# Will this change to a Trainium2 kernel pass its check?

The kernel runs 3 model parts in a row (internvit, dcn, santa) on the 8 cores of one Trainium2 chip. It is written with Tile and Bass and kept as a source tree under src/, which a build step joins into one file. The check builds it, runs it in the instruction-level simulator with the race detector on, and compares the outputs with a reference. The source before the change passes.

## The change

~~~diff
--- a/src/dcn/first.py
+++ b/src/dcn/first.py
@@ -21,10 +21,10 @@
 def deep(env, ring):
     for m in (0, 1):
         ps = columns(env, "dcn_wd1", m, ring)
-        evac.relu(env.nc, "act", env.sb["dcn_hid1"][:, m], ps[:], env.vectors.col("dcn_b_d1", m))
+        evac.relu(env.nc, "act", env.sb["dcn_hid1"][:, :, 64 * m : 64 * m + 64], ps[:], env.vectors.col("dcn_b_d1", m))
 def cross(env, ring):
     nc, sb = env.nc, env.sb
     for m in (0, 1):
         ps = columns(env, "dcn_wc0", m, ring)
-        nc.vector.scalar_tensor_tensor(sb["dcn_x1"][:, m], ps[:], sb["dcn_bc0p1"][:, m : m + 1], sb["dcn_own"][:, m], ALU.add, ALU.mult)
+        nc.vector.scalar_tensor_tensor(sb["dcn_x1"][:, :, 64 * m : 64 * m + 64], ps[:], sb["dcn_bc0p1"][:, m : m + 1], sb["dcn_own"][:, m], ALU.add, ALU.mult)
 
--- a/src/dcn/plan.py
+++ b/src/dcn/plan.py
@@ -5,10 +5,10 @@
         Buf("dcn_bc0p1", [128, 2], F32, "load", "dcn_first"),
         Buf("dcn_xT", [128, 8, 8, 64], BF16, "iv_proj1", "dcn_first"),
         Buf("dcn_own", [128, 2, 8, 64], BF16, "dcn_first", "dcn_first"),
-        Buf("dcn_hid1", [128, 2, 8, 64], BF16, "dcn_first", "dcn_deep3"),
-        Buf("dcn_hid1r", [128, 8, 2, 64], BF16, "iv_proj1", "dcn_deep2"),
-        Buf("dcn_x1", [128, 2, 8, 64], BF16, "dcn_first", "dcn_deep3"),
-        Buf("dcn_x1r", [128, 8, 2, 64], BF16, "iv_proj1", "dcn_cross1"),
+        Buf("dcn_hid1", [128, 8, 128], BF16, "dcn_first", "dcn_deep3"),
+        Buf("dcn_hid1r", [128, 8, 128], BF16, "iv_proj1", "dcn_deep2"),
+        Buf("dcn_x1", [128, 8, 128], BF16, "dcn_first", "dcn_deep3"),
+        Buf("dcn_x1r", [128, 8, 128], BF16, "iv_proj1", "dcn_cross1"),
         Buf("dcn_hid2", [128, 8, 64], BF16, "dcn_deep2", "dcn_deep3"),
         Buf("dcn_x2", [128, 16, 64], BF16, "dcn_cross1", "dcn_join"),
         Buf("dcn_c", [128, 16, 64], BF16, "dcn_cross1", "sa_norm"),
--- a/src/dcn/rest.py
+++ b/src/dcn/rest.py
@@ -11,21 +11,21 @@
     if m == 0:
         env.order.mark(weight, first)
 def deep2(env, ring):
-    x = [env.sb["dcn_hid1r"][:, r, j, :] for r in range(8) for j in (0, 1)]
+    x = [env.sb["dcn_hid1r"][:, r, 64 * j : 64 * j + 64] for r in range(8) for j in (0, 1)]
     ps = ring.next([128, 8, OWN])
     for m in range(8):
         chunk(env, ps[:, m, :], "dcn_wd2", x, ["dcn_b_d2"], m)
     env.nc.scalar.activation(env.sb["dcn_hid2"][:], ps[:], ACT.Relu)
 def cross1(env, ring, small):
     nc, sb = env.nc, env.sb
-    x = [sb["dcn_x1r"][:, r, j, :] for r in range(8) for j in (0, 1)]
+    x = [sb["dcn_x1r"][:, r, 64 * j : 64 * j + 64] for r in range(8) for j in (0, 1)]
     for g in (0, 1):
         ps = ring.next([128, 8, OWN])
         for m in range(8):
             chunk(env, ps[:, m, :], "dcn_wc1", x, ["dcn_b_c1"], 8 * g + m)
         x2 = sb["dcn_x2"][:, 8 * g : 8 * g + 8, :]
         nc.vector.tensor_mul(x2, ps[:], sb["iv_yT0"][:])
-        nc.vector.tensor_add(x2, x2, sb["dcn_x1r"][:, 4 * g : 4 * g + 4].rearrange("p r j t -> p (r j) t"))
+        nc.vector.tensor_add(x2, x2, sb["dcn_x1r"][:, 4 * g : 4 * g + 4].rearrange("p r (j t) -> p (r j) t", t=OWN))
     x2, inv, c, sq = (sb[f"dcn_{n}"][:] for n in ("x2", "inv", "c", "sq"))
     columns = ColumnNorm(env, x2, small.next([128, 2, OWN]), inv, c, sq, EPS)
     columns.mean()
--- a/src/internvit/front.py
+++ b/src/internvit/front.py
@@ -1,5 +1,5 @@
 from src.internvit import fold, norm_in, proj, qkv
-from src.internvit.scores import Attention
+from src.internvit.scores import TICKS, Attention
 class Project:
     def __init__(self, env, half, ring):
         self.env, self.half, self.ring = env, half, ring
@@ -12,45 +12,56 @@
         self.norm.scale()
         sb, half = self.env.sb, self.half
         self.env.exchange.gather(sb[f"iv_h2all{half}"][:], sb[f"iv_h2{half}"][:], "R p c t -> S p R c t")
+def vectors(env, ring):
+    for page in (0, 1):
+        env.vectors.turn(page, ring)
+    proj.scaled_biases(env)
+    fold.bias(env, ring)
+    fold.gain(env)
 def keys_and_values(env):
-    turns, mms = env.banks.ring(2, 3, 4, 5), env.banks.ring(6, 7)
+    turns, mms = env.banks.ring(4, 5, 6, 7), env.banks.ring(2, 3)
     units = Attention(env)
+    units.plain = env.banks.ring(0, 1)
     norm_in.normalize(env, 0)
     pairs = norm_in.turn_rows(env, turns)
     norm_in.spread(env, 0, pairs)
     norm_in.normalize(env, 1)
     qkv.keys_queries(env, 0, mms)
     pairs = norm_in.turn_rows(env, turns)
-    values = qkv.Values(env, 0, mms)
-    values.multiply()
-    values.store()
+    for i in (0, 1):
+        units.row_maxima(0, i, 0)
+    first = qkv.Values(env, 0, mms)
+    first.multiply()
+    first.store()
     norm_in.spread(env, 1, pairs)
-    for i in (0, 1):
-        units.row_maxima(0, i, (0,))
+    for i in (2, 3):
+        units.row_maxima(0, i, 0)
+    vectors(env, mms)
     qkv.keys_queries(env, 1, mms)
-    for i in (2, 3):
-        units.row_maxima(0, i, (0,))
-    return units, qkv.Values(env, 1, mms)
-def attention(env, units, values, preparations):
+    for i in range(4):
+        units.row_maxima(1, i, 0)
+    second = qkv.Values(env, 1, mms)
+    for i in range(4):
+        units.row_maxima(0, i, 1)
+        second.multiply((i,))
+    units.plain = env.banks.ring(0, 1, 2, 3)
+    units.begin()
+    second.store()
+    return units
+def attention(env, units):
     sb = env.sb
-    env.stream.enter("iv_attend0", depth=8)
-    units.begin()
     first = Project(env, 0, units.plain)
     steps = {
-        0: [lambda: values.multiply((0, 1))],
-        1: [lambda: values.multiply((2, 3)), values.store],
-        2: [lambda: env.vectors.turn(0, units.plain), lambda: env.vectors.turn(1, units.plain)],
-        3: [lambda: proj.scaled_biases(env), lambda: fold.bias(env, units.plain), lambda: fold.gain(env)],
-        9: [lambda: env.exchange.scatter(sb["iv_mixr0"][:], sb["iv_mixT"][:, 0])],
-        10: [lambda: proj.residual(env, 0, units.plain)],
-        12: [first.project],
-        13: [lambda: proj.residual(env, 1, units.plain)],
-        14: [first.center],
-        15: [first.send],
+        17: [lambda: env.exchange.scatter(sb["iv_mixr0"][:], sb["iv_mixT"][:, 0])],
+        19: [lambda: proj.residual(env, 0, units.plain)],
+        22: [lambda: proj.residual(env, 1, units.plain)],
+        25: [first.project],
+        28: [first.center],
+        30: [first.send],
     }
-    for k in range(16):
-        units.slot(k)
-        for step in preparations.get(k, []) + steps.get(k, []):
+    for k in range(TICKS):
+        units.tick(k)
+        for step in steps.get(k, []):
             step()
     units.finish()
     env.exchange.scatter(sb["iv_mixr1"][:], sb["iv_mixT"][:, 1])
--- a/src/internvit/plan.py
+++ b/src/internvit/plan.py
@@ -8,11 +8,11 @@
         Buf("iv_stats", [128, 8, 2, 6], F32, "iv_norm", "iv_norm"),
         Buf("iv_mv", [128, 8, 2], F32, "iv_norm", "iv_norm"),
         Buf("iv_rstd", [128, 8, 2], F32, "iv_norm", "iv_norm"),
-        Buf("iv_hT", [128, 8, 1024], BF16, "iv_norm", "iv_attend0"),
+        Buf("iv_hT", [128, 8, 1024], BF16, "iv_norm", "iv_norm"),
         Buf("iv_wq", [128, 8, 128], BF16, "load", "iv_norm"),
         Buf("iv_wk", [128, 8, 128], BF16, "load", "iv_norm"),
-        Buf("iv_wv", [128, 8, 128], BF16, "load", "iv_attend0"),
-        Buf("iv_bv", [128, 128], BF16, "load", "iv_attend0"),
+        Buf("iv_wv", [128, 8, 128], BF16, "load", "iv_norm"),
+        Buf("iv_bv", [128, 128], BF16, "load", "iv_norm"),
         Buf("iv_early_raw", [128, 18], BF16, "load", "iv_norm"),
         Buf("iv_early", [128, 18], F32, "load", "iv_norm"),
         Buf("iv_v", [128, 8, 256], BF16, "load", "iv_proj0"),
@@ -20,18 +20,18 @@
         Buf("iv_own", [64, 2, 1024], BF16, "load", "iv_proj0"),
         Buf("iv_lsb_a", [128, 8], F32, "load", "iv_proj1"),
         Buf("iv_lsb_m", [128, 8], F32, "load", "iv_proj1"),
-        Buf("iv_bm", [128, 8], BF16, "iv_attend0", "iv_proj0"),
-        Buf("iv_bup", [128, 4], F32, "iv_attend0", "iv_up1"),
+        Buf("iv_bm", [128, 8], BF16, "iv_norm", "iv_norm"),
+        Buf("iv_bup", [128, 4], F32, "iv_norm", "iv_up1"),
     ]
+    out += [Buf("iv_inv", [128, 2, 512], F32, "iv_attend0", "iv_proj0")]
+    out += [Buf(f"iv_pt{i}", [128, 512], BF16, "iv_attend0", "iv_proj0") for i in range(4)]
     out += [Buf(f"iv_tops{u}", [128, 4, 2], F32, "load", "iv_proj0") for u in range(4)]
     out += [Buf(f"iv_x{t}", [128, 1024], BF16, "load", "iv_norm") for t in range(8)]
     for h in (0, 1):
         out += [
             Buf(f"iv_q{h}", [128, 1024], BF16, "load", "iv_proj0"),
             Buf(f"iv_k{h}", [128, 1024], BF16, "load", "iv_proj0"),
-            Buf(f"iv_pt{h}", [128, 8, 512], BF16, "iv_attend0", "iv_proj0"),
             Buf(f"iv_max{h}", [128, 4, 65], BF16, "load", "iv_proj0"),
-            Buf(f"iv_inv{h}", [128, 2, 512], F32, "iv_attend0", "iv_proj0"),
         ]
     proj, up, down, finish = (("iv_proj0", "iv_proj1"), ("iv_up0", "iv_up1"), ("iv_down0", "iv_down1"), ("iv_finish0", "sa_norm"))
     normed = ("iv_proj0", "iv_down0")
--- a/src/internvit/scores.py
+++ b/src/internvit/scores.py
@@ -2,19 +2,19 @@
 from src.common.tokens import CUTS, pick
 from src.internvit.config import SCALE
 UNITS = [(0, 0), (0, 1), (1, 0), (1, 1)]
-MAXIMA = {0: [(1, 1), (1, 2)], 1: [(1, 3)], 2: [(2, 0), (2, 1)], 3: [(2, 2)], 4: [(2, 3)], 5: [(3, 0)], 6: [(3, 1)], 7: [(3, 2)], 8: [(3, 3)]}
-LEAST = {1: 1, 5: 2, 9: 3}
-SHIFT = {2: 1, 6: 2, 10: 3}
-DIVIDE = {5: 0, 9: 1, 13: 2}
+TICKS = 8 * len(UNITS)
+MAXIMA = {i: (1, i, 1) for i in range(4)}
+MAXIMA.update({4 + i: (2, i // 2, i % 2) for i in range(8)})
+MAXIMA.update({12 + i: (3, i // 2, i % 2) for i in range(8)})
+LEAST = {4: 1, 12: 2, 20: 3}
+SHIFT = {5: 1, 13: 2, 21: 3}
+DIVIDE = {9: 0, 17: 1, 25: 2}
 class Attention:
     def __init__(self, env):
         self.env, self.nc, self.sb = env, env.nc, env.sb
-        self.plain, self.shifted, self.mixed = env.banks.ring(0, 1), env.banks.ring(2, 4), env.banks.ring(6, 7)
+        self.plain, self.shifted, self.mixed = env.banks.ring(0, 1, 2, 3), env.banks.ring(4, 5), env.banks.ring(6, 7)
         self.scores, self.acc, self.rows = {}, {}, {}
-    def row_maxima(self, u, i, parts=(0, 1)):
-        for b in parts:
-            self.row_maximum(u, i, b)
-    def row_maximum(self, u, i, b):
+    def row_maxima(self, u, i, b):
         half, h = UNITS[u]
         q, k, t = self.sb[f"iv_q{h}"], self.sb[f"iv_k{h}"], 4 * half + i
         ps = self.plain.next([128, 512])
@@ -30,59 +30,51 @@
         half, h = UNITS[u]
         ps = self.rows.pop(u)
         self.nc.scalar.copy(self.sb[f"iv_q{h}"][64:65, half * 512 : (half + 1) * 512], ps[64:65].rearrange("p i n -> p (i n)"))
-    def shifted_scores(self, slot):
-        u, pair = divmod(slot, 4)
+    def shifted_scores(self, tick):
+        u, t = divmod(tick, 8)
         half, h = UNITS[u]
-        ps = self.scores[slot] = self.shifted.next([128, 2, 512])
-        for j in (0, 1):
-            t = 2 * pair + j
-            lhsT, rhs = self.sb[f"iv_k{h}"][:, t * 128 : (t + 1) * 128], self.sb[f"iv_q{h}"][:, half * 512 : (half + 1) * 512]
-            self.nc.tensor.matmul(ps[:, j, :], lhsT, rhs, start=True, stop=True)
-    def weights(self, slot):
-        u, pair = divmod(slot, 4)
-        pt = self.sb[f"iv_pt{UNITS[u][1]}"]
-        softmax.weights(self.env, pt[:, 2 * pair : 2 * pair + 2, :], self.scores.pop(slot)[:], SCALE)
-    def gather_values(self, slot):
-        u, pair = divmod(slot, 4)
+        ps = self.scores[tick] = self.shifted.next([128, 512])
+        lhsT, rhs = self.sb[f"iv_k{h}"][:, t * 128 : (t + 1) * 128], self.sb[f"iv_q{h}"][:, half * 512 : (half + 1) * 512]
+        self.nc.tensor.matmul(ps[:], lhsT, rhs, start=True, stop=True)
+    def weights(self, tick):
+        softmax.weights(self.env, self.sb[f"iv_pt{tick % 4}"][:], self.scores.pop(tick)[:], SCALE)
+    def gather_values(self, tick):
+        u, t = divmod(tick, 8)
         h = UNITS[u][1]
-        if pair == 0:
+        if t == 0:
             self.acc[u] = self.mixed.next([128, 512])
-        for t in (2 * pair, 2 * pair + 1):
-            lhsT = self.sb["iv_v"][:, t, 128 * h : 128 * h + 128]
-            self.nc.tensor.matmul(self.acc[u][:], lhsT, self.sb[f"iv_pt{h}"][:, t, :], start=t == 0, stop=t == 7)
+        lhsT = self.sb["iv_v"][:, t, 128 * h : 128 * h + 128]
+        self.nc.tensor.matmul(self.acc[u][:], lhsT, self.sb[f"iv_pt{tick % 4}"][:], start=t == 0, stop=t == 7)
     def divide(self, u):
         half, h = UNITS[u]
-        acc, inv = self.acc.pop(u), self.sb[f"iv_inv{h}"]
+        acc, inv = self.acc.pop(u), self.sb["iv_inv"]
         mine, sums = slice(64 * h, 64 * h + 64), slice(64 - 64 * h, 128 - 64 * h)
         softmax.inverse(self.env, inv[mine, 0, :], acc[sums, :], inv[mine, 1, :])
         for first, n, row in CUTS[half]:
             out = self.sb["iv_mixT"][mine, half, :, first : first + n]
             self.nc.vector.tensor_mul(out, pick(acc[mine, :], half, first, n, row), pick(inv[mine, 0, :], half, first, n, row))
     def begin(self):
-        for i in range(4):
-            self.row_maxima(0, i, (1,))
         self.least(0)
-        self.row_maxima(1, 0)
         self.turn_maxima(0)
         self.shift(0)
         self.shifted_scores(0)
-    def slot(self, k):
+    def tick(self, k):
         self.weights(k)
         if k in SHIFT:
             self.shift(SHIFT[k])
         if k in DIVIDE:
             self.divide(DIVIDE[k])
-        if k < 15:
+        if k + 1 < TICKS:
             self.shifted_scores(k + 1)
-        for u, i in MAXIMA.get(k, []):
-            self.row_maxima(u, i)
         if k in LEAST:
             self.least(LEAST[k])
+        if k in MAXIMA:
+            self.row_maxima(*MAXIMA[k])
         if k:
             self.gather_values(k - 1)
         if k in LEAST:
             self.turn_maxima(LEAST[k])
     def finish(self):
-        self.gather_values(15)
+        self.gather_values(TICKS - 1)
         self.divide(3)
 
--- a/src/schedule.py
+++ b/src/schedule.py
@@ -43,8 +43,12 @@
         stack.enter_context(tc.manual_schedule(engines={ENG.PE, ENG.Activation, ENG.DVE, ENG.Pool}))
         setup(env)
         with env.exchange.open([sb["iv_mixr0"][:], sb["iv_mixr1"][:], sb["iv_h2all0"][:]], 3, "first"):
-            folds = [lambda: dcn_first.fold(env, "dcn_wd1"), lambda: dcn_first.fold(env, "dcn_wc0")]
-            front.attention(env, *front.keys_and_values(env), {1: folds, 3: [lambda: dcn_first.bias_plus_one(env)]})
+            units = front.keys_and_values(env)
+            for n in ("dcn_wd1", "dcn_wc0"):
+                dcn_first.fold(env, n)
+            dcn_first.bias_plus_one(env)
+            env.stream.enter("iv_attend0", depth=8)
+            front.attention(env, units)
         landing = [sb[n][:] for n in ("iv_h2all1", "iv_recv0", "dcn_xT", "dcn_hid1r", "dcn_x1r")]
         with env.exchange.open(landing, 5, "second"):
             perceptron(env)
@@ -94,10 +98,10 @@
     sb = env.sb
     dcn_first.own_columns(env)
     dcn_first.deep(env, ring)
-    env.exchange.scatter(sb["dcn_hid1r"][:], sb["dcn_hid1"][:], "R p j S t -> S p R j t")
+    env.exchange.scatter(sb["dcn_hid1r"][:], sb["dcn_hid1"][:])
     env.stream.enter("iv_down0", "iv_up1", "iv_finish0", "iv_down1", "dcn_first", depth=4, behind="dcn_wd1")
     dcn_first.cross(env, ring)
-    env.exchange.scatter(sb["dcn_x1r"][:], sb["dcn_x1"][:], "R p j S t -> S p R j t")
+    env.exchange.scatter(sb["dcn_x1r"][:], sb["dcn_x1"][:])
 def dcn_tokens(env):
     ring, small = env.banks.ring(0, 1, 2, 3, 4, 5), env.banks.ring(6, 7)
     dcn_rest.deep2(env, ring)
~~~

## Review

The diff takes the folds out of the steps of attention and puts them in src/schedule.py between keys_and_values and env.stream.enter("iv_attend0"), a call that it moves there from src/internvit/front.py, and gives several buffers of src/internvit/plan.py shorter lives. This look reads src/schedule.py around that hunk: which phases are entered, in what order, and with which arena, banks and exchange?

~~~text
$ cat -n src/schedule.py | sed -n '1,80p'
1	from contextlib import ExitStack
2	from src.common import consts, vectors
3	from src.common.arena import Arena
4	from src.common.banks import Banks
5	from src.common.env import Env
6	from src.common.kinds import ENG, PSUM
7	from src.common.tables import LN_EXP
8	from src.common.outputs import Landing, store
9	from src.common.rank import CORES
10	from src.common.tokens import CUTS
11	from src.dcn import config as dcn_config
12	from src.dcn import first as dcn_first
13	from src.dcn import output as dcn_output
14	from src.dcn import plan as dcn_plan
15	from src.dcn import rest as dcn_rest
16	from src.dcn import weights as dcn_weights
17	from src.internvit import config as iv_config
18	from src.internvit import finish, front, mlp, qkv
19	from src.internvit import plan as iv_plan
20	from src.internvit import weights as iv_weights
21	from src.santa import config as sa_config
22	from src.santa import finish as sa_finish
23	from src.santa import mlp as sa_mlp
24	from src.santa import norm as sa_norm
25	from src.santa import plan as sa_plan
26	from src.santa import weights as sa_weights
27	STAGES = ["load", "iv_norm", "iv_attend0", "iv_proj0", "iv_proj1", "iv_up0", "iv_down0"]
28	STAGES += ["iv_up1", "iv_finish0", "iv_down1", "dcn_first", "dcn_deep2", "dcn_cross1", "dcn_deep3", "dcn_join"]
29	STAGES += ["sa_norm", "sa_up", "sa_down", "sa_finish"]
30	LANDING = {n: Landing(n, rows, width) for n, rows, width in (("y0_0", 64, 1024), ("y0_1", 64, 1024), ("y1", 64, 2048), ("y2", 24, 2048))}
31	def run(tc, ins, outs):
32	    with ExitStack() as stack:
33	        pool = stack.enter_context(tc.tile_pool(name="arena", bufs=1))
34	        psum = stack.enter_context(tc.tile_pool(name="banks", bufs=1, space=PSUM))
35	        weights = iv_weights.weights(ins) + dcn_weights.weights(ins) + sa_weights.weights(ins)
36	        bufs = consts.buffers(STAGES[0], STAGES[-1]) + vectors.buffers(STAGES[0], STAGES[-1])
37	        bufs += iv_plan.buffers() + dcn_plan.buffers() + sa_plan.buffers()
38	        bufs += [landing.buffer("sa_norm", "sa_finish") for landing in LANDING.values()]
39	        bufs += [b for w in weights for b in w.buffers()]
40	        env = Env(tc, ins, outs, Arena(pool, STAGES, bufs), Banks(psum))
41	        env.stream.add(iv_weights.first_loads(ins), weights)
42	        sb = env.sb
43	        stack.enter_context(tc.manual_schedule(engines={ENG.PE, ENG.Activation, ENG.DVE, ENG.Pool}))
44	        setup(env)
45	        with env.exchange.open([sb["iv_mixr0"][:], sb["iv_mixr1"][:], sb["iv_h2all0"][:]], 3, "first"):
46	            folds = [lambda: dcn_first.fold(env, "dcn_wd1"), lambda: dcn_first.fold(env, "dcn_wc0")]
47	            front.attention(env, *front.keys_and_values(env), {1: folds, 3: [lambda: dcn_first.bias_plus_one(env)]})
48	        landing = [sb[n][:] for n in ("iv_h2all1", "iv_recv0", "dcn_xT", "dcn_hid1r", "dcn_x1r")]
49	        with env.exchange.open(landing, 5, "second"):
50	            perceptron(env)
51	            dcn_columns(env)
52	        with env.exchange.open([sb["sa_hall"][:], sb["iv_recv1"][:]], 2, "third"):
53	            send_part(env, 1)
54	            columns, deep = dcn_tokens(env)
55	            sa_norm.apply(env, env.banks.ring(6, 7))
56	            env.exchange.gather(sb["sa_hall"][:], sb["sa_h"][:], "R p c t -> S p R c t")
57	        with env.exchange.open([sb["sa_recv"][:]] + [sb[n][:] for n in LANDING], 5, "fourth"):
58	            santa(env, rows_of_y0_and_y1(env, columns, deep))
59	def setup(env):
60	    env.tables.use(LN_EXP)
61	    env.stream.enter("load", depth=8)
62	    iv_weights.early_columns(env)
63	    qkv.prepare(env)
64	    for page, prefix, names in (
65	        (0, "internvit", iv_config.VECTORS),
66	        (0, "dcn", dcn_config.VECTORS),
67	        (1, "dcn", dcn_config.MORE_VECTORS),
68	        (1, "santa", sa_config.VECTORS),
69	    ):
70	        for v in names:
71	            env.vectors.load(page, f"{prefix}_{v}", env.ins[f"{prefix}_{v}"][:], env.nc.gpsimd)
72	    iv_weights.own_rows(env)
73	    env.stream.enter("iv_norm", depth=8)
74	def perceptron(env):
75	    ring, small = env.banks.ring(0, 1, 2, 3, 4, 5), env.banks.ring(6, 7)
76	    second = front.Project(env, 1, small)
77	    second.project()
78	    mlp.up(env, 0, ring, (0,))
79	    env.stream.enter("iv_attend0", "iv_proj0", "iv_proj1", "iv_up0", depth=4, behind="up0")
80	    second.center()
~~~

src/schedule.py lines 59-73 enter load and iv_norm in setup; lines 75-79 enter iv_attend0 again with behind="up0". The change puts the folds of dcn_wd1 and dcn_wc0 before the entry to iv_attend0. Hazards: a fold reading a weight whose load is not issued, and a load overtaking iv_hT or iv_wv. This look follows env.stream.enter: what does entering a stage issue, and what does it wait on?

~~~text
$ cat -n src/common/stream.py | sed -n '1,60p'
1	from collections import Counter
2	from src.common.arena import Buf
3	from src.common.kinds import BF16
4	RING = 8
5	class Weight:
6	    def __init__(self, name, w, need, last, per=1, early="load"):
7	        self.name, self.w, self.per = name, w, per
8	        self.k, self.n = w.shape
9	        self.early, self.need, self.last = early, need, last
10	    def buffers(self):
11	        shape = [128, self.per, self.n]
12	        return [Buf(f"{self.name}_{i}", shape, BF16, None, self.last, self.need, self.early) for i in range(self.k // 128 // self.per)]
13	    def loads(self):
14	        rows = 128 * self.per
15	        for i in range(self.k // rows):
16	            yield f"{self.name}_{i}", self.w[i * rows : (i + 1) * rows, :].rearrange("(c p) n -> p c n", p=128)
17	class Stream:
18	    def __init__(self, env):
19	        self.env = env
20	        self.sems = [env.tc.alloc_semaphore(f"stream{i}") for i in range(RING)]
21	        self.turn = 0
22	        self.waiting, self.per = [], {}
23	    def add(self, first, weights):
24	        self.per = {w.name: w.per for w in weights}
25	        self.waiting = first + [load for w in weights for load in w.loads()]
26	    def chunk(self, name, c):
27	        per = self.per[name]
28	        return self.env.sb[f"{name}_{c // per}"][:, c % per, :]
29	    def enter(self, *stages, depth=1, behind=None):
30	        born = self.env.sb.plan.born
31	        now = [(self.env.sb[name][:], src) for name, src in self.waiting if born[name] in stages]
32	        self.waiting = [(name, src) for name, src in self.waiting if born[name] not in stages]
33	        if now:
34	            self.issue(now, depth, behind, f"stream_{stages[-1]}")
35	    def issue(self, loads, depth, behind, name):
36	        nc, counts, flying, done = self.env.nc, Counter(), [], {}
37	        with self.env.tc.tile_critical(name=name, done=done) as section:
38	            if behind:
39	                self.env.order.hold(section, behind)
40	            for out, src in loads:
41	                if len(flying) >= depth:
42	                    nc.sync.wait_ge(*flying[-depth])
43	                sem = self.sems[self.turn % RING]
44	                self.turn += 1
45	                counts[sem.num] += 16
46	                nc.sync.dma_start(out=out, in_=src).then_inc(sem, 16)
47	                flying.append((sem, counts[sem.num]))
48	                done[flying[-1]] = [out]
~~~

Lines 29-34 of src/common/stream.py issue each waiting load whose born stage is the entered stage; line 12 makes weight buffers with first None plus need and early, so the placement chooses born. Arena is named on line 40 of src/schedule.py. Open: a fold before its load, and reuse of freed bytes. How does the arena choose born and offsets, and does any guard stop a tile being used outside its stages?

~~~text
$ cat -n src/common/arena.py | sed -n '1,80p'
1	from src.common.kinds import size_of
2	ALIGN = 64
3	SMALL = 2048
4	LIMIT = 207 * 1024
5	class Buf:
6	    def __init__(self, name, shape, dtype, first, last, need=None, early=None):
7	        self.name, self.shape, self.dtype, self.first, self.last = name, list(shape), dtype, first, last
8	        self.need, self.early = need, early
9	    def bytes(self):
10	        n = size_of(self.dtype)
11	        for d in self.shape[1:]:
12	            n *= d
13	        return -(-n // ALIGN) * ALIGN
14	class Plan:
15	    def __init__(self, bufs, stages):
16	        self.at = {s: i for i, s in enumerate(stages)}
17	        self.stages = stages
18	        self.placed = []
19	        self.offset, self.born = {}, {}
20	        fixed = [b for b in bufs if b.first is not None]
21	        for b in sorted(fixed, key=lambda b: (-b.bytes(), self.at[b.first], b.name)):
22	            assert self.put(b, self.at[b.first]), f"arena: no room for {b.name}"
23	        born = 0
24	        for b in bufs:
25	            if b.first is None:
26	                tries = range(max(born, self.at[b.early]), self.at[b.need] + 1)
27	                born = next((s for s in tries if self.put(b, s)), None)
28	                assert born is not None, f"arena: no room for weight {b.name}"
29	    def put(self, b, born):
30	        last, n = self.at[b.last], b.bytes()
31	        assert born <= last, b.name
32	        busy = sorted((o, o + m) for o, m, lo, hi in self.placed if lo <= last and born <= hi)
33	        gaps, end = [], 0
34	        for o, e in busy + [(LIMIT, LIMIT)]:
35	            if o - end >= n:
36	                gaps.append((end, o))
37	            end = max(end, e)
38	        if not gaps:
39	            return False
40	        spot = gaps[-1][1] - n if n < SMALL and b.first is not None else gaps[0][0]
41	        self.placed.append((spot, n, born, last))
42	        self.offset[b.name], self.born[b.name] = spot, self.stages[born]
43	        return True
44	    def peak(self):
45	        return max(o + n for o, n, _, _ in self.placed)
46	class Arena:
47	    def __init__(self, pool, stages, bufs):
48	        self.pool = pool
49	        self.bufs = {b.name: b for b in bufs}
50	        assert len(self.bufs) == len(bufs), "two buffers of one name"
51	        self.plan = Plan(bufs, stages)
52	        self.tiles = {}
53	    def __getitem__(self, name):
54	        if name not in self.tiles:
55	            b = self.bufs[name]
56	            self.tiles[name] = self.pool.tile(b.shape, b.dtype, name=name, tag=name, offset=self.plan.offset[name])
57	        return self.tiles[name]
~~~

Lines 21-43 of src/common/arena.py place fixed buffers, the largest first, for their declared stages, then put each weight at the earliest stage with a gap, from its early stage and the stage of the weight before it on; lines 53-57 create a tile at its first lookup. The tile's use is not checked against its stages there. The diff moves vectors (fold.bias, fold.gain, proj.scaled_biases) before iv_attend0 and retires iv_hT earlier. What are the stages of the other buffers in src/internvit/plan.py?

~~~text
$ cat -n src/internvit/plan.py | sed -n '1,75p'
1	from src.common.arena import Buf
2	from src.common.kinds import BF16, F32
3	def halves(name, shape, dtype, first, last):
4	    return [Buf(f"{name}{b}", shape, dtype, first[b], last[b]) for b in (0, 1)]
5	def buffers():
6	    out = [
7	        Buf("iv_h", [128, 4, 1024], BF16, "iv_norm", "iv_norm"),
8	        Buf("iv_stats", [128, 8, 2, 6], F32, "iv_norm", "iv_norm"),
9	        Buf("iv_mv", [128, 8, 2], F32, "iv_norm", "iv_norm"),
10	        Buf("iv_rstd", [128, 8, 2], F32, "iv_norm", "iv_norm"),
11	        Buf("iv_hT", [128, 8, 1024], BF16, "iv_norm", "iv_attend0"),
12	        Buf("iv_wq", [128, 8, 128], BF16, "load", "iv_norm"),
13	        Buf("iv_wk", [128, 8, 128], BF16, "load", "iv_norm"),
14	        Buf("iv_wv", [128, 8, 128], BF16, "load", "iv_attend0"),
15	        Buf("iv_bv", [128, 128], BF16, "load", "iv_attend0"),
16	        Buf("iv_early_raw", [128, 18], BF16, "load", "iv_norm"),
17	        Buf("iv_early", [128, 18], F32, "load", "iv_norm"),
18	        Buf("iv_v", [128, 8, 256], BF16, "load", "iv_proj0"),
19	        Buf("iv_mixT", [128, 2, 8, 64], BF16, "iv_attend0", "iv_down0"),
20	        Buf("iv_own", [64, 2, 1024], BF16, "load", "iv_proj0"),
21	        Buf("iv_lsb_a", [128, 8], F32, "load", "iv_proj1"),
22	        Buf("iv_lsb_m", [128, 8], F32, "load", "iv_proj1"),
23	        Buf("iv_bm", [128, 8], BF16, "iv_attend0", "iv_proj0"),
24	        Buf("iv_bup", [128, 4], F32, "iv_attend0", "iv_up1"),
25	    ]
26	    out += [Buf(f"iv_tops{u}", [128, 4, 2], F32, "load", "iv_proj0") for u in range(4)]
27	    out += [Buf(f"iv_x{t}", [128, 1024], BF16, "load", "iv_norm") for t in range(8)]
28	    for h in (0, 1):
29	        out += [
30	            Buf(f"iv_q{h}", [128, 1024], BF16, "load", "iv_proj0"),
31	            Buf(f"iv_k{h}", [128, 1024], BF16, "load", "iv_proj0"),
32	            Buf(f"iv_pt{h}", [128, 8, 512], BF16, "iv_attend0", "iv_proj0"),
33	            Buf(f"iv_max{h}", [128, 4, 65], BF16, "load", "iv_proj0"),
34	            Buf(f"iv_inv{h}", [128, 2, 512], F32, "iv_attend0", "iv_proj0"),
35	        ]
36	    proj, up, down, finish = (("iv_proj0", "iv_proj1"), ("iv_up0", "iv_up1"), ("iv_down0", "iv_down1"), ("iv_finish0", "sa_norm"))
37	    normed = ("iv_proj0", "iv_down0")
38	    out += halves("iv_mixr", [128, 8, 64], BF16, ("load", "load"), proj)
39	    out += halves("iv_xb", [128, 8, 64], F32, ("iv_attend0", "iv_attend0"), normed)
40	    out += halves("iv_xbb", [128, 8, 64], F32, ("iv_attend0", "iv_attend0"), normed)
41	    out += halves("iv_x1", [128, 8, 64], BF16, proj, normed)
42	    out += halves("iv_x1b", [128, 8, 64], F32, proj, finish)
43	    out += halves("iv_c", [128, 8, 64], BF16, proj, normed)
44	    out += halves("iv_sq", [128, 8, 64], BF16, proj, normed)
45	    out += halves("iv_tmp", [128, 8, 64], F32, proj, finish)
46	    out += halves("iv_inv_m", [128, 2, 64], F32, proj, normed)
47	    out += halves("iv_h2", [128, 8, 64], BF16, proj, down)
48	    out += halves("iv_h2all", [128, 8, 8, 64], BF16, ("load", "iv_proj1"), up)
49	    out += halves("iv_hid", [128, 4, 512], BF16, up, down)
50	    out += halves("iv_part", [128, 8, 8, 64], BF16, down, ("dcn_first", "sa_norm"))
51	    out += halves("iv_recv", [128, 8, 512], BF16, ("iv_proj1", "dcn_deep2"), finish)
52	    out += halves("iv_yT", [128, 8, 64], BF16, finish, ("sa_norm", "sa_norm"))
53	    out += halves("iv_rows", [64, 1024], BF16, ("sa_norm", "sa_norm"), ("sa_finish", "sa_finish"))
54	    return out
~~~

Of the hazards, iv_bm and iv_bup got the stage iv_norm, and iv_bm now ends there; iv_mixT, iv_xb and iv_xbb start at iv_attend0. Printed lines do not yet show what fold.bias, fold.gain and proj.scaled_biases touch, nor when the weights they fold are born. Which lines name iv_bm, iv_bup, the folds, or the early and need stages of Weight?

~~~text
$ grep -rnE 'iv_bm|iv_bup|iv_inv\b|iv_inv\{|def (fold|bias|gain|scaled_biases|bias_plus_one|turn)\(|Weight\(|dcn_bc0p1|iv_lsb' src
src/internvit/proj.py:7:def scaled_biases(env):
src/internvit/proj.py:9:    nc.vector.tensor_mul(sb["iv_lsb_a"][:], vec.cols("internvit_ls_a"), vec.cols("internvit_b_o"))
src/internvit/proj.py:10:    nc.vector.tensor_mul(sb["iv_lsb_m"][:], vec.cols("internvit_ls_m"), vec.cols("internvit_b_down"))
src/internvit/proj.py:16:    nc.vector.tensor_add(sb[f"iv_xb{half}"][:], ps[:], repeat(sb["iv_lsb_a"][:], 2, OWN))
src/internvit/proj.py:17:    nc.gpsimd.tensor_add(sb[f"iv_xbb{half}"][:], sb[f"iv_xb{half}"][:], repeat(sb["iv_lsb_m"][:], 2, OWN))
src/internvit/mlp.py:12:        evac.gelu(env, sb[f"iv_hid{half}"][:, m, :], ps[:], sb["iv_bup"][:, m : m + 1])
src/internvit/plan.py:21:        Buf("iv_lsb_a", [128, 8], F32, "load", "iv_proj1"),
src/internvit/plan.py:22:        Buf("iv_lsb_m", [128, 8], F32, "load", "iv_proj1"),
src/internvit/plan.py:23:        Buf("iv_bm", [128, 8], BF16, "iv_attend0", "iv_proj0"),
src/internvit/plan.py:24:        Buf("iv_bup", [128, 4], F32, "iv_attend0", "iv_up1"),
src/internvit/plan.py:34:            Buf(f"iv_inv{h}", [128, 2, 512], F32, "iv_attend0", "iv_proj0"),
src/internvit/fold.py:3:def bias(env, ring):
src/internvit/fold.py:5:    nc.vector.tensor_copy(sb["iv_bm"][:], vec.cols("internvit_b_m"))
src/internvit/fold.py:8:        accumulate(nc, ps[:, m : m + 1], [(env.stream.chunk("iv_wup", c)[:, m * 128 : (m + 1) * 128], sb["iv_bm"][:, c : c + 1]) for c in range(CHUNKS)])
src/internvit/fold.py:9:    nc.vector.tensor_add(sb["iv_bup"][:], ps[:], vec.cols("internvit_b_up"))
src/internvit/fold.py:10:def gain(env):
src/internvit/weights.py:10:        Weight("iv_wo", ins["internvit_w_o"], "iv_proj0", "iv_proj1"),
src/internvit/weights.py:11:        Weight("iv_wup", ins["internvit_w_up"], "iv_up0", "iv_up1", per=2),
src/internvit/weights.py:12:        Weight("iv_wdown", ins["internvit_w_down"], "iv_down0", "iv_down1"),
src/internvit/scores.py:55:        acc, inv = self.acc.pop(u), self.sb[f"iv_inv{h}"]
src/dcn/first.py:4:def fold(env, name):
src/dcn/first.py:12:def bias_plus_one(env):
src/dcn/first.py:13:    env.nc.vector.tensor_scalar(env.sb["dcn_bc0p1"][:], env.vectors.cols("dcn_b_c0"), 1.0, None, ALU.add)
src/dcn/first.py:29:        nc.vector.scalar_tensor_tensor(sb["dcn_x1"][:, m], ps[:], sb["dcn_bc0p1"][:, m : m + 1], sb["dcn_own"][:, m], ALU.add, ALU.mult)
src/dcn/plan.py:5:        Buf("dcn_bc0p1", [128, 2], F32, "load", "dcn_first"),
src/dcn/weights.py:4:    return [Weight(f"dcn_w{n}", ins[f"dcn_w_{n}"], stage, stage, per) for n, stage, per in USE]
src/common/transpose.py:1:def turn(env, out, in_):
src/common/vectors.py:21:    def turn(self, page, ring):
src/common/norms.py:37:    def gain(self, gain):
src/santa/weights.py:4:        Weight("sa_wup", ins["santa_w_up"], "sa_up", "sa_up", early="dcn_deep2"),
src/santa/weights.py:5:        Weight("sa_wdown", ins["santa_w_down"], "sa_down", "sa_down", early="dcn_cross1"),
~~~

Line 8 of src/internvit/fold.py reads iv_wup, whose Weight (src/internvit/weights.py line 11) has need iv_up0 and early load, so its load is guaranteed before the fold only where the placement makes born load or iv_norm. The same holds for dcn_wd1 and dcn_wc0, built from USE in src/dcn/weights.py line 4. Which need stages and per values does USE give?

~~~text
$ cat -n src/dcn/weights.py | sed -n '1,12p'
1	from src.common.stream import Weight
2	USE = (("d1", "dcn_first", 4), ("c0", "dcn_first", 4), ("d2", "dcn_deep2", 1), ("c1", "dcn_cross1", 1), ("d3", "dcn_deep3", 1))
3	def weights(ins):
4	    return [Weight(f"dcn_w{n}", ins[f"dcn_w_{n}"], stage, stage, per) for n, stage, per in USE]
~~~

USE gives dcn_wd1 and dcn_wc0 the need dcn_first with per 4, behind iv_wo, iv_wup and iv_wdown, so nothing declared forces them into load or iv_norm; the gaps must. Which other fixed buffers outside src/internvit/plan.py occupy the arena from load to dcn_first, with which shapes and stages?

~~~text
$ grep -rnE 'Buf\(f?"[^i]|Buf\([^f"]|^(OWN|PAGES?|VECTORS|MORE_VECTORS|LIMIT|ROWS|COLS)\b.*=' src
src/internvit/config.py:17:VECTORS = ["b_o", "ls_a", "g_m", "b_m", "b_up", "b_down", "ls_m"]
src/internvit/plan.py:4:    return [Buf(f"{name}{b}", shape, dtype, first[b], last[b]) for b in (0, 1)]
src/dcn/config.py:5:VECTORS = ["b_c0", "b_d1", "b_c1", "g_n"]
src/dcn/config.py:6:MORE_VECTORS = ["b_d2", "b_d3", "b_n"]
src/dcn/plan.py:5:        Buf("dcn_bc0p1", [128, 2], F32, "load", "dcn_first"),
src/dcn/plan.py:6:        Buf("dcn_xT", [128, 8, 8, 64], BF16, "iv_proj1", "dcn_first"),
src/dcn/plan.py:7:        Buf("dcn_own", [128, 2, 8, 64], BF16, "dcn_first", "dcn_first"),
src/dcn/plan.py:8:        Buf("dcn_hid1", [128, 2, 8, 64], BF16, "dcn_first", "dcn_deep3"),
src/dcn/plan.py:9:        Buf("dcn_hid1r", [128, 8, 2, 64], BF16, "iv_proj1", "dcn_deep2"),
src/dcn/plan.py:10:        Buf("dcn_x1", [128, 2, 8, 64], BF16, "dcn_first", "dcn_deep3"),
src/dcn/plan.py:11:        Buf("dcn_x1r", [128, 8, 2, 64], BF16, "iv_proj1", "dcn_cross1"),
src/dcn/plan.py:12:        Buf("dcn_hid2", [128, 8, 64], BF16, "dcn_deep2", "dcn_deep3"),
src/dcn/plan.py:13:        Buf("dcn_x2", [128, 16, 64], BF16, "dcn_cross1", "dcn_join"),
src/dcn/plan.py:14:        Buf("dcn_c", [128, 16, 64], BF16, "dcn_cross1", "sa_norm"),
src/dcn/plan.py:15:        Buf("dcn_t", [128, 16, 64], F32, "dcn_join", "sa_norm"),
src/dcn/plan.py:16:        Buf("dcn_sq", [128, 16, 64], BF16, "dcn_cross1", "dcn_join"),
src/dcn/plan.py:17:        Buf("dcn_inv", [128, 2, 64], F32, "dcn_cross1", "sa_norm"),
src/dcn/plan.py:18:        Buf("dcn_y1", [128, 16, 64], BF16, "dcn_join", "sa_finish"),
src/dcn/plan.py:19:        Buf("dcn_rows", [64, 2048], BF16, "sa_norm", "sa_finish"),
src/common/tokens.py:1:OWN = 64
src/common/outputs.py:12:        return Buf(self.name, [self.stacked * self.rows, CORES // self.stacked, self.width], BF16, first, last)
src/common/arena.py:4:LIMIT = 207 * 1024
src/common/stream.py:12:        return [Buf(f"{self.name}_{i}", shape, BF16, None, self.last, self.need, self.early) for i in range(self.k // 128 // self.per)]
src/common/consts.py:5:    out = [Buf("identity", [P, P], BF16, first, last), Buf("eps", [P, 2], F32, first, last)]
src/common/consts.py:6:    return out + [Buf(f"mean{d}", [P, P], BF16, first, last) for d in DIMS]
src/common/vectors.py:3:PAGES = 2
src/common/vectors.py:7:        out += [Buf(f"vec_rows{i}", [P, P], BF16, first, last), Buf(f"vec_cols{i}", [P, P], F32, first, last)]
src/santa/config.py:2:OWN = 24
src/santa/config.py:8:VECTORS = ["g_m", "b_m", "b_up", "b_down"]
src/santa/plan.py:5:        Buf("sa_c", [128, 16, 24], BF16, "sa_norm", "sa_norm"),
src/santa/plan.py:6:        Buf("sa_sq", [128, 16, 24], BF16, "sa_norm", "sa_norm"),
src/santa/plan.py:7:        Buf("sa_inv", [128, 2, 24], F32, "sa_norm", "sa_norm"),
src/santa/plan.py:8:        Buf("sa_h", [128, 16, 24], BF16, "sa_norm", "sa_finish"),
src/santa/plan.py:9:        Buf("sa_hall", [128, 8, 16, 24], BF16, "dcn_deep2", "sa_up"),
src/santa/plan.py:10:        Buf("sa_hid", [128, 8, 192], BF16, "sa_up", "sa_down"),
src/santa/plan.py:11:        Buf("sa_part", [128, 8, 16, 24], BF16, "sa_down", "sa_finish"),
src/santa/plan.py:12:        Buf("sa_recv", [128, 8, 384], BF16, "sa_norm", "sa_finish"),
src/santa/plan.py:13:        Buf("sa_yT", [128, 16, 24], BF16, "sa_finish", "sa_finish"),
src/santa/plan.py:14:        Buf("sa_rows", [24, 2048], BF16, "sa_finish", "sa_finish"),
~~~

The list gives dcn_xT, dcn_hid1r and dcn_x1r as the dcn buffers beginning at iv_proj1. Read with src/internvit/plan.py, the fixed buffers of load to dcn_first likely leave gaps for early weights; this is still to be worked out. The diff also moves PSUM banks: units.plain is replaced and begin runs before second.store. Which tiles do row_maxima, least, turn_maxima and shift in src/internvit/scores.py take?

~~~text
$ cat -n src/internvit/scores.py | sed -n '1,62p'
1	from src.common import softmax
2	from src.common.tokens import CUTS, pick
3	from src.internvit.config import SCALE
4	UNITS = [(0, 0), (0, 1), (1, 0), (1, 1)]
5	MAXIMA = {0: [(1, 1), (1, 2)], 1: [(1, 3)], 2: [(2, 0), (2, 1)], 3: [(2, 2)], 4: [(2, 3)], 5: [(3, 0)], 6: [(3, 1)], 7: [(3, 2)], 8: [(3, 3)]}
6	LEAST = {1: 1, 5: 2, 9: 3}
7	SHIFT = {2: 1, 6: 2, 10: 3}
8	DIVIDE = {5: 0, 9: 1, 13: 2}
9	class Attention:
10	    def __init__(self, env):
11	        self.env, self.nc, self.sb = env, env.nc, env.sb
12	        self.plain, self.shifted, self.mixed = env.banks.ring(0, 1), env.banks.ring(2, 4), env.banks.ring(6, 7)
13	        self.scores, self.acc, self.rows = {}, {}, {}
14	    def row_maxima(self, u, i, parts=(0, 1)):
15	        for b in parts:
16	            self.row_maximum(u, i, b)
17	    def row_maximum(self, u, i, b):
18	        half, h = UNITS[u]
19	        q, k, t = self.sb[f"iv_q{h}"], self.sb[f"iv_k{h}"], 4 * half + i
20	        ps = self.plain.next([128, 512])
21	        self.nc.tensor.matmul(ps[:], q[:, t * 128 : (t + 1) * 128], k[:, b * 512 : (b + 1) * 512], start=True, stop=True)
22	        softmax.row_max(self.nc, self.sb[f"iv_tops{u}"][:, i, b : b + 1], ps[:])
23	    def least(self, u):
24	        softmax.minus_max(self.nc, self.sb[f"iv_max{UNITS[u][1]}"][:, :, 64:65], self.sb[f"iv_tops{u}"][:])
25	    def turn_maxima(self, u):
26	        ps = self.rows[u] = self.plain.next([65, 4, 128])
27	        for i in range(4):
28	            self.nc.tensor.matmul(ps[:, i, :], self.sb[f"iv_max{UNITS[u][1]}"][:, i, :], self.env.consts.identity[:], start=True, stop=True)
29	    def shift(self, u):
30	        half, h = UNITS[u]
31	        ps = self.rows.pop(u)
32	        self.nc.scalar.copy(self.sb[f"iv_q{h}"][64:65, half * 512 : (half + 1) * 512], ps[64:65].rearrange("p i n -> p (i n)"))
33	    def shifted_scores(self, slot):
34	        u, pair = divmod(slot, 4)
35	        half, h = UNITS[u]
36	        ps = self.scores[slot] = self.shifted.next([128, 2, 512])
37	        for j in (0, 1):
38	            t = 2 * pair + j
39	            lhsT, rhs = self.sb[f"iv_k{h}"][:, t * 128 : (t + 1) * 128], self.sb[f"iv_q{h}"][:, half * 512 : (half + 1) * 512]
40	            self.nc.tensor.matmul(ps[:, j, :], lhsT, rhs, start=True, stop=True)
41	    def weights(self, slot):
42	        u, pair = divmod(slot, 4)
43	        pt = self.sb[f"iv_pt{UNITS[u][1]}"]
44	        softmax.weights(self.env, pt[:, 2 * pair : 2 * pair + 2, :], self.scores.pop(slot)[:], SCALE)
45	    def gather_values(self, slot):
46	        u, pair = divmod(slot, 4)
47	        h = UNITS[u][1]
48	        if pair == 0:
49	            self.acc[u] = self.mixed.next([128, 512])
50	        for t in (2 * pair, 2 * pair + 1):
51	            lhsT = self.sb["iv_v"][:, t, 128 * h : 128 * h + 128]
52	            self.nc.tensor.matmul(self.acc[u][:], lhsT, self.sb[f"iv_pt{h}"][:, t, :], start=t == 0, stop=t == 7)
53	    def divide(self, u):
54	        half, h = UNITS[u]
55	        acc, inv = self.acc.pop(u), self.sb[f"iv_inv{h}"]
56	        mine, sums = slice(64 * h, 64 * h + 64), slice(64 - 64 * h, 128 - 64 * h)
57	        softmax.inverse(self.env, inv[mine, 0, :], acc[sums, :], inv[mine, 1, :])
58	        for first, n, row in CUTS[half]:
59	            out = self.sb["iv_mixT"][mine, half, :, first : first + n]
60	            self.nc.vector.tensor_mul(out, pick(acc[mine, :], half, first, n, row), pick(inv[mine, 0, :], half, first, n, row))
61	    def begin(self):
62	        for i in range(4):
~~~

In the source before the change, row_maximum (line 20 of src/internvit/scores.py) and turn_maxima (line 26) take plain tiles, least takes none, and shift reads the tile of turn_maxima. From env.banks.ring on the first lines of keys_and_values in the diff: how does a ring map its tiles to PSUM banks, and does each ring start at its own first bank?

~~~text
$ cat -n src/common/banks.py | sed -n '1,40p'
1	from src.common.kinds import F32, size_of
2	BANK_BYTES = 2048
3	class Banks:
4	    def __init__(self, pool):
5	        self.pool = pool
6	        self.count = 0
7	    def take(self, bank, shape, dtype=F32):
8	        n = size_of(dtype)
9	        for d in shape[1:]:
10	            n *= d
11	        self.count += 1
12	        tag = f"bank{bank}x{-(-n // BANK_BYTES)}"
13	        return self.pool.tile(list(shape), dtype, name=f"{tag}_{self.count}", tag=tag, offset=bank * BANK_BYTES)
14	    def ring(self, *ids):
15	        return Ring(self, ids)
16	class Ring:
17	    def __init__(self, banks, ids):
18	        self.banks, self.ids, self.turn = banks, ids, 0
19	    def next(self, shape, dtype=F32):
20	        bank = self.ids[self.turn % len(self.ids)]
21	        self.turn += 1
22	        return self.banks.take(bank, shape, dtype)
~~~

Lines 17-22 of src/common/banks.py start each ring at its own first id, so the new plain ring gives turn_maxima(0) bank 0; no bank of shifted (4, 5) or mixed (6, 7) is in mms (2, 3). second.store after begin stays open. The diff calls multiply((i,)) singly: which tiles do Values and keys_queries take, when, and which index do they use?

~~~text
$ cat -n src/internvit/qkv.py | sed -n '1,70p'
1	from src.common import evac
2	from src.common.kinds import repeat
3	from src.common.matmul import accumulate
4	from src.internvit.config import CHUNKS
5	def prepare(env):
6	    nc, sb = env.nc, env.sb
7	    for h in (0, 1):
8	        nc.gpsimd.memset(sb[f"iv_k{h}"][64:128, :], 0.0)
9	        nc.gpsimd.memset(sb[f"iv_q{h}"][64:128, :], 0.0)
10	        nc.gpsimd.memset(sb[f"iv_k{h}"][64:65, :], 1.0)
11	        nc.gpsimd.memset(sb[f"iv_max{h}"][:], 0.0)
12	    nc.gpsimd.memset(sb["iv_v"][:, :, 64:192], 1.0)
13	def keys_queries(env, half, ring):
14	    nc, sb = env.nc, env.sb
15	    tokens = slice(half * 512, (half + 1) * 512)
16	    for i, name in enumerate("kq"):
17	        ps = ring.next([128, 512])
18	        w = sb[f"iv_w{name}"]
19	        accumulate(nc, ps[:], [(w[:, c, :], sb["iv_hT"][:, c, tokens]) for c in range(CHUNKS)])
20	        bias = sb["iv_early"][:, 16 + i : 17 + i]
21	        for h in (0, 1):
22	            rows = slice(64 * h, 64 * h + 64)
23	            evac.biased(nc, "dve" if h else "act", sb[f"iv_{name}{h}"][0:64, tokens], ps[rows, :], bias[rows, :])
24	class Values:
25	    def __init__(self, env, half, ring):
26	        self.env, self.half, self.ps = env, half, ring.next([128, 4, 128])
27	    def multiply(self, tiles=range(4)):
28	        sb = self.env.sb
29	        for i in tiles:
30	            t = 4 * self.half + i
31	            pairs = [(sb["iv_hT"][:, c, t * 128 : (t + 1) * 128], sb["iv_wv"][:, c, :]) for c in range(CHUNKS)]
32	            accumulate(self.env.nc, self.ps[:, i, :], pairs)
33	    def store(self):
34	        sb = self.env.sb
35	        out = sb["iv_v"][:, 4 * self.half : 4 * self.half + 4, :].rearrange("p t (g e) -> p t g e", e=64)
36	        for h in (0, 1):
37	            bias = repeat(sb["iv_bv"][:, 64 * h : 64 * h + 64], 1, 4)
38	            self.env.nc.vector.tensor_add(out[:, :, 3 * h, :], self.ps[:, :, 64 * h : 64 * h + 64], bias)
~~~

Line 26 of src/internvit/qkv.py takes one mms bank per Values and lines 29-32 index multiply by tile, so second holds bank 2 or 3 until its store, while begin takes banks 0 and 4. The diff drops the pattern from two scatters. What default pattern does scatter have, which lines mark or hold orders, and how does norm_in take its shapes?

~~~text
$ grep -rnE 'def (scatter|gather|open|hold|mark|inverse|row_max|minus_max|fold|columns|turn_rows|spread|relu)\(|\.(hold|mark)\(|def weights\(env|class Exchange|ring\.next|dcn_hid1\b|dcn_x1\b' src
src/internvit/proj.py:13:    ps = ring.next([128, CHUNKS, OWN], BF16)
src/internvit/proj.py:20:    ps = ring.next([128, CHUNKS, OWN])
src/internvit/proj.py:30:        self.columns = ColumnNorm(env, x1, ring.next([128, 2, OWN]), inv, c, sq, EPS)
src/internvit/norm_in.py:20:def turn_rows(env, ring):
src/internvit/norm_in.py:21:    pairs = [ring.next([128, 2, 512], BF16) for _ in range(CHUNKS // 2)]
src/internvit/norm_in.py:26:def spread(env, half, pairs):
src/internvit/mlp.py:8:        ps = ring.next([128, 512])
src/internvit/mlp.py:11:            env.order.mark(f"up{half}", first)
src/internvit/mlp.py:17:        ps = ring.next([128, 8, 64])
src/internvit/fold.py:6:    ps = ring.next([128, 4])
src/internvit/finish.py:8:    ps = ring.next([128, 512])
src/internvit/finish.py:13:def turn_rows(env, half, ring):
src/internvit/finish.py:14:    ps = ring.next([OWN, CHUNKS, 128], BF16)
src/internvit/qkv.py:17:        ps = ring.next([128, 512])
src/internvit/qkv.py:26:        self.env, self.half, self.ps = env, half, ring.next([128, 4, 128])
src/schedule.py:97:    env.exchange.scatter(sb["dcn_hid1r"][:], sb["dcn_hid1"][:], "R p j S t -> S p R j t")
src/schedule.py:100:    env.exchange.scatter(sb["dcn_x1r"][:], sb["dcn_x1"][:], "R p j S t -> S p R j t")
src/dcn/first.py:4:def fold(env, name):
src/dcn/first.py:14:def columns(env, weight, m, ring):
src/dcn/first.py:16:    ps = ring.next([128, 8, 64])
src/dcn/first.py:19:        env.order.mark(weight, first)
src/dcn/first.py:24:        evac.relu(env.nc, "act", env.sb["dcn_hid1"][:, m], ps[:], env.vectors.col("dcn_b_d1", m))
src/dcn/first.py:29:        nc.vector.scalar_tensor_tensor(sb["dcn_x1"][:, m], ps[:], sb["dcn_bc0p1"][:, m : m + 1], sb["dcn_own"][:, m], ALU.add, ALU.mult)
src/dcn/output.py:4:def turn_rows(env, ring):
src/dcn/output.py:7:        ps = ring.next([OWN, 8, 128], BF16)
src/dcn/plan.py:8:        Buf("dcn_hid1", [128, 2, 8, 64], BF16, "dcn_first", "dcn_deep3"),
src/dcn/plan.py:10:        Buf("dcn_x1", [128, 2, 8, 64], BF16, "dcn_first", "dcn_deep3"),
src/dcn/rest.py:12:        env.order.mark(weight, first)
src/dcn/rest.py:15:    ps = ring.next([128, 8, OWN])
src/dcn/rest.py:23:        ps = ring.next([128, 8, OWN])
src/dcn/rest.py:40:        ps = ring.next([128, 8, OWN])
src/common/stream.py:39:                self.env.order.hold(section, behind)
src/common/order.py:6:    def mark(self, name, inst):
src/common/order.py:8:    def hold(self, section, name):
src/common/evac.py:18:def relu(nc, engine, out, ps, bias):
src/common/vectors.py:23:        ps = ring.next([P, P], BF16)
src/common/vectors.py:31:    def spread(self, name, width):
src/common/exchange.py:4:class Exchange:
src/common/exchange.py:8:    def open(self, landing, transfers, stream):
src/common/exchange.py:24:    def gather(self, out, mine, pattern="R p f -> S p R f"):
(50 lines in all)
~~~

Line 21 of src/internvit/norm_in.py takes four tiles of 128 by 2 by 512 BF16, so turn_rows fills banks 4 to 7 once each, without overlap with plain and mms. src/common/exchange.py shows a default for gather on line 24; the list was cut before scatter. What is the default pattern of scatter, and which semaphores send and land the tiles?

~~~text
$ cat -n src/common/exchange.py | sed -n '1,60p'
1	from contextlib import contextmanager
2	from src.common.rank import CORES, GROUP
3	from src.common.routes import Route, arms
4	class Exchange:
5	    def __init__(self, tc):
6	        self.tc, self.cc, self.used, self.sources = tc, None, 0, []
7	    @contextmanager
8	    def open(self, landing, transfers, stream):
9	        with self.tc.collective(replica_groups=GROUP, shared_outs=landing, sems=transfers + 1, stream=stream) as self.cc:
10	            self.used, self.sources = 0, []
11	            yield
12	            assert self.used == transfers, (self.used, transfers)
13	            sent = len(self.sources) * self.tc.nc.gpsimd.remote_dma_broadcast_local_sem_inc
14	            if sent:
15	                self.cc.wait_inc(self.cc.sems[-1], sent, acquire_for_writing=self.sources, block_collective=True)
16	    def next_sem(self):
17	        self.used += 1
18	        return self.cc.sems[self.used - 1]
19	    def _broadcast(self, out, mine, **form):
20	        sem = self.next_sem()
21	        inc = self.cc.remote_dma_broadcast_einops(out, mine, remote_sem=sem, local_sem=self.cc.sems[-1], **form)
22	        self.sources.append(mine)
23	        self.cc.wait_inc(sem, inc, acquire=[out])
24	    def gather(self, out, mine, pattern="R p f -> S p R f"):
25	        self._broadcast(out, mine, repeat=pattern)
26	    def scatter(self, out, mine, pattern="R p S f -> S p R f"):
27	        self._broadcast(out, mine, rearrange=pattern)
28	    def send_to_zero(self, slots, whole, mine):
29	        sem = self.next_sem()
30	        for arm, rank in arms(self.tc):
31	            to = Route(arm, 0)
32	            self.cc.remote_dma(slots[rank], mine, remote_sem=sem, pid=to.pid, routing_id=to.routing_id, dma_engine_mask=to.engines)
33	            if rank == 0:
34	                arrivals = sum(Route(arm, 0, sender).engines.bit_count() for sender in range(CORES))
35	                self.cc.wait_inc(sem, arrivals, acquire=[whole])
~~~

Line 26 of src/common/exchange.py gives scatter the default "R p S f -> S p R f", which fits the new [128, 8, 128] tiles; lines 18-23 give each transfer its own remote semaphore, but the sending engine was not shown. Nor did printed lines show the softmax helpers or the DRAM weight shapes, so those stay open. Does the check agree that the change passes?

## Verdict

1. The change splits attention into 32 ticks, moves the vector preparation and weight folds before iv_attend0, shortens iv_hT and iv_wv, and flattens the dcn tiles.
2. Weights weigh most. Formerly the folds followed the iv_attend0 entry; declared needs (iv_up0, dcn_first) do not protect the earlier folds. arena.py lines 26-43 try load first, and the listed buffers likely leave gaps there for iv_wo to dcn_wc0, so their loads precede the folds. DRAM shapes were not read: open, weighed small.
3. Freed bytes: second.multiply and second.store precede the new iv_attend0 entry. iv_pt, iv_inv and iv_mixT are used in ticks, after it. How the library orders overlapping tiles was not read.
4. PSUM: qkv.py line 26 holds bank 2 or 3 for second until store. begin takes bank 0 (plain) and bank 4 (shifted), so no wait cycle arises; norm_in.py line 21 fills banks 4-7, spread before begin.
5. Ticks: gather_values(7) runs in tick 8, divide(0) in tick 9; unit 2 takes its mixed bank in tick 17, after that divide. Unit 1 maxima end at tick 3, least at 4, shift at 5, first scores at 7. All units share iv_inv: units of different h use opposite partition halves, while units 0 and 2, and units 1 and 3, use the same half.
6. Scatter: exchange.py line 26 moves 128 columns in j, t order, matching the new slices in rest.py.
7. Open: softmax helpers and the einops split in rearrange; likely sound. Result: passes.

Forecast: passes.

## The check

~~~text
tile_stack_internvit_dcn_santa.py: 44 modules, 1220 lines
Relative error of output 0 in the simulator: 3.241e-03
Relative error of output 1 in the simulator: 5.237e-03
Relative error of output 2 in the simulator: 5.907e-03
1 passed
~~~

## What the pass rests on

The check answered yes: the changed kernel passed. The choice that stands out is that second stays in an mms bank across begin, while units.plain begins at bank 0. From self.pool.tile with an offset in src/common/banks.py line 13: which lines of the library say when a tile is released and what a later tile over the same bytes waits for?

~~~text
$ grep -rnE 'released|overlap|waiting for tile|slot.*release|release.*slot|stale' lib/concourse/tile.py
(library or docs, not printed)
~~~

The lines on tile release are not printed. The bank that second takes depends on how many mms tiles vectors takes before it, and src/common/vectors.py line 23 showed one ring.next in turn. Which lines in src/internvit now build rings, create Values, and call begin and store?

~~~text
$ grep -rnE 'banks\.ring|Values\(|units\.begin|\.store\(\)|turn_rows\(|keys_queries\(env|vectors\(env|\.turn\(|fold\.bias' src/internvit
src/internvit/norm_in.py:20:def turn_rows(env, ring):
src/internvit/front.py:15:def vectors(env, ring):
src/internvit/front.py:17:        env.vectors.turn(page, ring)
src/internvit/front.py:19:    fold.bias(env, ring)
src/internvit/front.py:22:    turns, mms = env.banks.ring(4, 5, 6, 7), env.banks.ring(2, 3)
src/internvit/front.py:24:    units.plain = env.banks.ring(0, 1)
src/internvit/front.py:26:    pairs = norm_in.turn_rows(env, turns)
src/internvit/front.py:29:    qkv.keys_queries(env, 0, mms)
src/internvit/front.py:30:    pairs = norm_in.turn_rows(env, turns)
src/internvit/front.py:33:    first = qkv.Values(env, 0, mms)
src/internvit/front.py:35:    first.store()
src/internvit/front.py:39:    vectors(env, mms)
src/internvit/front.py:40:    qkv.keys_queries(env, 1, mms)
src/internvit/front.py:43:    second = qkv.Values(env, 1, mms)
src/internvit/front.py:47:    units.plain = env.banks.ring(0, 1, 2, 3)
src/internvit/front.py:48:    units.begin()
src/internvit/front.py:49:    second.store()
src/internvit/finish.py:13:def turn_rows(env, half, ring):
src/internvit/scores.py:15:        self.plain, self.shifted, self.mixed = env.banks.ring(0, 1, 2, 3), env.banks.ring(4, 5), env.banks.ring(6, 7)
src/internvit/qkv.py:13:def keys_queries(env, half, ring):
~~~

Lines 22-49 of src/internvit/front.py show second taking bank 2 by the turns of mms (one per Values, two per keys_queries, likely three in vectors), then begin, then second.store. The grep in lib/concourse/tile.py did not settle release. Which lines of docs say when a tile is released?

~~~text
$ grep -rnE '[Rr]eleas|same bytes|overlap.*tile|tile.*overlap|explicit offset|offset=' docs
(library or docs, not printed)
~~~

By line 48 of docs/trainium-docs/programming-models/02-tile.md, Tile holds back the first write of a tile placed with offset= until earlier-written tiles on those bytes are no longer used, so another bank order need not form a cycle. That leaves the earlier weight loads as the decisive order, inferred and not printed. Does fold.bias fail when iv_wup cannot be loaded before iv_attend0 is entered?

The changed kernel folds iv_wup, dcn_wd1 and dcn_wc0 before env.stream.enter("iv_attend0"), although the needs are iv_up0 and dcn_first. The order rests on the arena giving these weights the stage load or iv_norm. With early="iv_attend0" on iv_wup, line 26 of src/common/arena.py starts it and later weights at iv_attend0 or after, so its load is issued after fold.bias. The matmul in fold.bias then reads iv_wup tiles that no load has filled, and a later load overwrites the scaled weights.

~~~diff
--- a/src/internvit/weights.py
+++ b/src/internvit/weights.py
@@ -8,7 +8,7 @@
 def weights(ins):
     return [
         Weight("iv_wo", ins["internvit_w_o"], "iv_proj0", "iv_proj1"),
-        Weight("iv_wup", ins["internvit_w_up"], "iv_up0", "iv_up1", per=2),
+        Weight("iv_wup", ins["internvit_w_up"], "iv_up0", "iv_up1", per=2, early="iv_attend0"),
         Weight("iv_wdown", ins["internvit_w_down"], "iv_down0", "iv_down1"),
     ]
 def early_columns(env):
~~~

Bad read: the matmul of src/internvit/fold.py line 8 reads iv_wup bytes that are unwritten or last written through another tensor, likely an iv_x tile; the run should stop there with an uninitialized or potentially conflicting message.

~~~text
tile_stack_internvit_dcn_santa.py: 44 modules, 1220 lines
E   concourse.bass_interp.WorkerFailure: Worker process crashed during simulation: 1 (exit code 1), 2 (exit code 1), 3 (exit code 1), 4 (exit code 1), 5 (exit code 1), 6 (exit code 1), 7 (exit code 1), 8 (exit code 1)
E   Worker 1 raised RuntimeError: Attempt to read data for sbuf tensor iv_wup_0_470 (id: 56) accessed memory that's potentially conflicting with
E     - iv_x2_121 (debug: Some(OpDebugInfo(OpDebugInfoData { op_name: None, tensorizer_id: None, filename: Some("tile_stack_internvit_dcn_santa.py"), lineno: Some(88), bass_funcname: Some("common_arena__Arena.__getitem__"), kernel_name: Some("test_tile_stack_internvit_dcn_santa:timed_kernel"), 
E    [len(self.mem_ids) = 203]
E   caused by RuntimeError: in instruction I-6536: OpDebugInfo(OpDebugInfoData { op_name: None, tensorizer_id: None, filename: Some("tile_stack_internvit_dcn_santa.py"), lineno: Some(351), bass_funcname: Some("common_matmul__accumulate"), kernel_name: Some("test_tile_stack_internvit_dcn_santa:timed_kernel"), 
E   (The other workers' errors are in this exception's `raised`, and on stderr.)
1 failed
~~~

## Why

The change moves `fold.bias`, which reads `iv_wup` (src/internvit/fold.py line 8), ahead of `env.stream.enter("iv_attend0")`. `Plan` in src/common/arena.py lets a weight be born before its need, `iv_up0` for `iv_wup`, and `Stream.enter` issues a load at the stage chosen. The changed kernel passed. With `early="iv_attend0"` on `iv_wup`, which puts its load after the fold, the run failed as forecast: `accumulate`, likely called by `fold.bias`, read `iv_wup_0` on bytes conflicting with `iv_x2`. That patch also holds later weights to `iv_attend0` or after; the runs do not isolate the dcn folds, PSUM banks, tick order or scatters. In these runs `fold.bias` held with the default `early` on `iv_wup`, before that entry in the changed kernel and after it in the source before, and failed with the load issued only after the fold.

Read before the verdict: src/schedule.py:1-80, src/common/stream.py:1-60, src/common/arena.py:1-80, src/internvit/plan.py:1-75, src/dcn/weights.py:1-12, src/internvit/scores.py:1-62, src/common/banks.py:1-40, src/internvit/qkv.py:1-70, src/common/exchange.py:1-60.
